# Will this change to a Trainium2 kernel pass its check?

The kernel runs 3 model parts in a row (aimv2, helium, llama1b) on the 8 cores of one Trainium2 chip. It is written with Tile and Bass and kept as a source tree under src/, which a build step joins into one file. The check builds it, runs it in the instruction-level simulator with the race detector on, and compares the outputs with a reference. The source before the change passes.

## The change

~~~diff
--- a/src/aimv2/close.py
+++ b/src/aimv2/close.py
@@ -1,6 +1,6 @@
 from concourse import mybir
 from src.aimv2 import config, output
-from src.common import consts, pe
+from src.common import consts, evac, pe
 ALU = mybir.AluOpType
 ACT = mybir.ActivationFunctionType
 def reduce(nc, A, L, R, h, p):
@@ -30,10 +30,11 @@
                                     start=True, stop=True)
         n[c] = bank, L.pe.up(last)
     for c, (bank, at) in n.items():
-        L.pe.hold(nc.vector, at)
-        at = L.dve.up(nc.vector.tensor_copy(out=A[f"a_rows{h}"][:, 0, c * 512:(c + 1) * 512], in_=A.f32(bank)[0:32, :]))
-        R.free(bank, L.dve)
-    L.dve.hold(nc.vector, at)
+        L.pe.hold(nc.vector if c else nc.scalar, at)
+        evac.copy(nc, L, "dve" if c else "act", A[f"a_rows{h}"][:, 0, c * 512:(c + 1) * 512], A.f32(bank)[0:32, :])
+        R.free(bank, L.dve if c else L.act)
+    L.act.hold(nc.vector, L.act.n)
+    L.dve.hold(nc.vector, L.dve.n)
     L.dve.up(nc.vector.tensor_copy(out=A[f"a_rows{h}"][:, 1, :], in_=A[f"a_rows{h}"][:, 0, :]))
-    L.dve.last(A[f"a_rows{h}"])
+    L.ends(A, act=f"a_rows{h}", dve=f"a_rows{h}")
 
--- a/src/aimv2/stages.py
+++ b/src/aimv2/stages.py
@@ -5,7 +5,6 @@
 from src.common import norms, pe
 from src.helium import angles, fold
 from src.helium import loads as h_loads
-from src.llama1b import cache
 from src.llama1b import loads as l_loads
 def attention(K):
     with K.section("aimv2_attention") as (nc, A, L, W, R):
@@ -31,8 +30,7 @@
             s = projection.project(nc, A, L, R, g, n)
             if g == 0:
                 L.pe.hold(nc.sync, A.ready["a_mixS", 0][1])
-                for name in ("q", "k"):
-                    h_loads.raw(nc, A, W, K.ins, name)
+                h_loads.raw(nc, A, W, K.ins, "q")
         pe.warm(nc, A, L, 2)
         n = projection.factor(nc, A, L, R, A["a_sq"], A["a_rs"][:, :], s, 1024, config.EPS)
         for h in range(2):
@@ -55,8 +53,6 @@
         hidden.down(nc, A, L, R, h, p, 0)
         if h == 0:
             fold.chunks(nc, A, L, W, "k", range(4 * p, 4 * p + 4))
-        else:
-            cache.pairs(nc, A, L, W, "K", p)
         L.ends(A, pe=f"a_wd a_hid{h}")
     send(K, h, p)
 def first_up(K):
@@ -65,8 +61,8 @@
             hidden.up(nc, A, L, R, h, m)
             if m == 1:
                 L.pe.hold(nc.sync, L.pe.n)
-                h_loads.raw(nc, A, W, K.ins, "v")
-                h_loads.output(nc, A, W, K.ins)
+                for name in ("k", "v"):
+                    h_loads.raw(nc, A, W, K.ins, name)
         L.ends(A, pe="a_wg a_wu a_hmT0 a_hmT1", act="a_sil0 a_sil1", dve="a_sil1 a_hid1")
 def second_up(K):
     with K.section("aimv2_up1") as (nc, A, L, W, R):
@@ -74,13 +70,17 @@
             hidden.up(nc, A, L, R, 1, m)
             if m == 1:
                 L.pe.hold(nc.sync, L.pe.n)
-                l_loads.cache(nc, A, W, K.ins, "K")
+                h_loads.output(nc, A, W, K.ins)
             fold.chunks(nc, A, L, W, "v", range(4 * m - 4, 4 * m))
         nc.scalar.preload_act_table_set(norms.TABLES)
         for p in range(2):
             s = closing.reduce(nc, A, L, R, 0, p)
         pe.warm(nc, A, L, 2)
         closing.norm(nc, A, L, R, 0, s)
+        L.dve.hold(nc.sync, L.dve.n)
+        l_loads.side(nc, A, W, K.ins, "v")
+        l_loads.side(nc, A, W, K.ins, "k")
+        l_loads.weights(nc, A, W, K.ins)
         L.ends(A, pe="a_wg a_wu a_hmT1 a_rp00 a_rp01 a_sq0 ones consts", act="a_sil1 a_y0 a_sq0 a_rs0 eps",
                dve="a_y0 a_rs0 a_x1")
     K.X.move(K.A["a_uT0"][:, :, :, :], K.A["a_u0"][:, :, :], repeat="R p k t -> S p R k t")
@@ -89,8 +89,7 @@
         for p in range(2):
             s = closing.reduce(nc, A, L, R, 1, p)
         L.pe.hold(nc.sync, L.pe.n)
-        l_loads.side(nc, A, W, K.ins, "v")
-        l_loads.side(nc, A, W, K.ins, "k")
+        l_loads.cache(nc, A, W, K.ins, "K")
         closing.norm(nc, A, L, R, 1, s)
         L.ends(A, pe="a_rp10 a_rp11 a_sq1 ones consts", act="a_y1 a_sq1 a_rs1 eps", dve="a_y1 a_rs1 a_x1")
     K.X.move(K.A["a_uT1"][:, :, :, :], K.A["a_u1"][:, :, :], repeat="R p k t -> S p R k t")
--- a/src/common/layout.py
+++ b/src/common/layout.py
@@ -1,14 +1,12 @@
 REGIONS = (
-    (("a_x", "a_hs", "a_hT", "a_wq", "a_wk", "a_wv", "a_qT", "a_kT", "a_v", "a_p", "a_pT", "a_mixT"),
-     ("a_yp00", "a_yp01", "a_yp10", "a_yp11", "a_sil0", "a_sil1", "a_hid0", "a_hid1", "l_K2", "l_V", "l_w")),
-    (("a_wo",),
-     ("l_KT", "l_wo")),
+    (("a_x", "a_hs", "a_hT", "a_wq", "a_wk", "a_wv", "a_qT", "a_kT", "a_v", "a_mixT"),
+     ("a_sil0", "a_sil1", "a_hid0", "a_hid1", "l_K2", "l_V", "l_w")),
+    (("a_p",), ("a_yp00", "a_yp01"), ("a_rows0",)),
+    (("a_pT",), ("a_yp10", "a_yp11"), ("a_rows1",)),
+    (("a_wo",), ("l_KT", "l_wo")),
     (("h_wq", "h_wk", "h_wv"),
      ("h_qb", "h_t2", "h_qr", "h_p0", "h_p1", "h_p2", "l_wk", "l_pT", "l_dg", "l_vx", "l_M", "l_kn", "l_a", "l_b")),
-    (("l_K",),
-     ("h_pT0", "h_pT1", "h_pT2", "l_p", "a_rows0")),
-    (("a_wg", "a_wu", "a_wd"),
-     ("l_V2", "l_yp", "l_qk", "l_v", "a_rows1"),
-     ("l_y2",)),
+    (("l_K",), ("h_pT0", "h_pT1", "h_pT2", "l_p")),
+    (("a_wg", "a_wu", "a_wd"), ("l_V2", "l_yp", "l_qk", "l_v"), ("l_y2",)),
 )
 
--- a/src/helium/stages.py
+++ b/src/helium/stages.py
@@ -30,7 +30,7 @@
     with K.section("helium_scout") as (nc, A, L, W, R):
         projection.scout(nc, A, L, R)
         L.pe.hold(nc.sync, L.pe.n)
-        l_loads.weights(nc, A, W, K.ins)
+        l_loads.cache(nc, A, W, K.ins, "V")
     K.X.move(K.A["h_x3A"][:, :, :, :], K.A["h_x3"][:, :, :], repeat="R p n t -> S p R n t")
 def output(K, i):
     with K.section(f"helium_output{i}") as (nc, A, L, W, R):
--- a/src/llama1b/stages.py
+++ b/src/llama1b/stages.py
@@ -8,9 +8,13 @@
 def constants(K):
     with K.section("llama1b_constants") as (nc, A, L, W, R):
         cache.constants(nc, A, L)
-def keys(K, pairs):
+def pairs(K):
+    with K.section("llama1b_pairs") as (nc, A, L, W, R):
+        for c in range(2):
+            cache.pairs(nc, A, L, W, "K", c)
+def keys(K, which):
     with K.section("llama1b_keys") as (nc, A, L, W, R):
-        for a in pairs:
+        for a in which:
             cache.turn(nc, A, L, R, a, "dve" if a % 2 else "act", 0)
 def values(K):
     with K.section("llama1b_values") as (nc, A, L, W, R):
@@ -25,7 +29,6 @@
     with K.section("llama1b_gain") as (nc, A, L, W, R):
         projections.gain(nc, A, L)
         L.dve.hold(nc.sync, 1)
-        loads.cache(nc, A, W, K.ins, "V")
         loads.output(nc, A, W, K.ins)
 def project(K):
     with K.section("llama1b_project") as (nc, A, L, W, R):
--- a/src/schedule.py
+++ b/src/schedule.py
@@ -17,41 +17,44 @@
         aimv2.second_up(K)
         aimv2.down(K, 1, 0)
         aimv2.down(K, 1, 1)
+        aimv2.rows(K, 0)
         helium.project(K, 0)
         helium.turn(K, 0)
         aimv2.close(K)
         helium.weights(K, 0)
-        llama.keys(K, range(0, 4))
-        aimv2.rows(K, 0)
         helium.mix(K, 0)
         llama.merge(K)
-        llama.keys(K, range(4, 8))
+        llama.pairs(K)
         aimv2.rows(K, 1)
+        llama.keys(K, range(0, 4))
         helium.scout(K)
         helium.send(K, 0)
         helium.project(K, 1)
         llama.gain(K)
         helium.turn(K, 1)
+        llama.project(K)
         aimv2.result(K, 0)
         aimv2.result(K, 1)
-        llama.project(K)
+        llama.keys(K, range(4, 8))
         helium.weights(K, 1)
+        llama.weights(K)
         helium.weights(K, 2)
-        llama.weights(K)
         helium.mix(K, 1)
         llama.values(K)
         llama.mix(K)
         helium.mix(K, 2)
+        store(K, outs[0][:, :].rearrange("(i p) n -> p i n", p=128), K.A["a_y0A"][:, :, :])
         llama.output(K)
         for i in range(3):
             helium.output(K, i)
+            if i:
+                store_block(K, outs, i - 1)
         llama.total(K)
-        results(K, outs)
-def results(K, outs):
-    nc, A = K.nc, K.A
+        store_block(K, outs, 2)
+        store(K, outs[2][:, :], K.A["l_y2"][:, :])
+def store(K, out, src):
     with K.tc.If(K.pid == 0):
-        nc.sync.dma_start(out=outs[0][:, :].rearrange("(i p) n -> p i n", p=128), in_=A["a_y0A"][:, :, :])
-        for i in range(3):
-            nc.sync.dma_start(out=outs[1][i * 128:(i + 1) * 128, :], in_=A[f"h_y1A{i}"][:, :, :].rearrange("p r n -> p (r n)"))
-        nc.sync.dma_start(out=outs[2][:, :], in_=A["l_y2"][:, :])
+        K.nc.sync.dma_start(out=out, in_=src)
+def store_block(K, outs, i):
+    store(K, outs[1][i * 128:(i + 1) * 128, :], K.A[f"h_y1A{i}"][:, :, :].rearrange("p r n -> p (r n)"))
 
~~~

## Review

The change moves loads, stores, tile regions and stage order across several files. Which files make up src?

~~~text
$ wc -l src/*
    1 src/NAME
   38 src/aimv2/attend.py
   38 src/aimv2/close.py
   26 src/aimv2/config.py
   52 src/aimv2/front.py
   32 src/aimv2/loads.py
   43 src/aimv2/mlp.py
   35 src/aimv2/norm.py
   53 src/aimv2/output.py
   25 src/aimv2/qkv.py
  109 src/aimv2/stages.py
  206 src/build.py
   35 src/common/arena.py
   31 src/common/consts.py
    3 src/common/dtypes.py
    7 src/common/evac.py
   31 src/common/exchange.py
   30 src/common/kit.py
   34 src/common/lanes.py
   13 src/common/layout.py
   21 src/common/norms.py
   17 src/common/pe.py
   15 src/common/ring.py
   14 src/common/softmax.py
   23 src/common/stream.py
   16 src/helium/angles.py
   58 src/helium/attend.py
   17 src/helium/config.py
   21 src/helium/fold.py
   16 src/helium/loads.py
   24 src/helium/output.py
   29 src/helium/qkv.py
   25 src/helium/rope.py
   39 src/helium/stages.py
   33 src/llama1b/cache.py
   14 src/llama1b/config.py
   20 src/llama1b/loads.py
   32 src/llama1b/mix.py
   37 src/llama1b/output.py
   24 src/llama1b/project.py
   48 src/llama1b/rope.py
   36 src/llama1b/scores.py
   49 src/llama1b/stages.py
   14 src/main.py
   56 src/schedule.py
 1540 total
~~~

The listing gave arena.py and lanes.py under src/common. How does arena.py place tiles in the regions of layout.py?

~~~text
$ cat -n src/common/arena.py | sed -n '1,35p'
1	from src.common import layout
2	from src.common.dtypes import BF, F32
3	BASE = 16512
4	def width(shape, dtype):
5	    n = 2 if dtype == BF else 4
6	    for s in shape[1:]:
7	        n *= s
8	    return (n + 31) // 32 * 32
9	class Arena:
10	    def __init__(self, nc):
11	        self.nc, self.end, self.t, self.ready = nc, BASE, {}, {}
12	        self.banks = [nc.alloc_psum_tensor(f"bank{i}", (128, 512), F32) for i in range(8)]
13	    def place(self, name, shape, dtype=BF):
14	        t = self.nc.alloc_sbuf_tensor_at(name, tuple(shape), dtype, offset=self.end)
15	        self.end += width(shape, dtype)
16	        self.t[name] = t
17	        return t
18	    def plan(self, *tables):
19	        todo = {name: (shape, dtype) for table in tables for name, shape, dtype in table}
20	        for generations in layout.REGIONS:
21	            start = top = self.end
22	            for names in generations:
23	                self.end = start
24	                for name in names:
25	                    self.place(name, *todo.pop(name))
26	                top = max(top, self.end)
27	            self.end = top
28	        for name, (shape, dtype) in todo.items():
29	            self.place(name, shape, dtype)
30	    def __getitem__(self, name):
31	        return self.t[name]
32	    def f32(self, b):
33	        return self.banks[b][:, :]
34	    def bf16(self, b):
35	        return self.banks[b][:, :].bitcast(BF)
~~~

The listing gave lanes.py with 34 lines under src/common. What do hold, up, last, ends and n do in it, and which counts do they use?

~~~text
$ cat -n src/common/lanes.py | sed -n '1,34p'
1	from contextlib import contextmanager
2	class Lane:
3	    def __init__(self, home, name):
4	        self.home, self.sem, self.n, self.seen = home, home.tc.alloc_semaphore(name), 0, {}
5	    def up(self, ins, by=1):
6	        ins.then_inc(self.sem, by)
7	        self.n += by
8	        return self.n
9	    def hold(self, engine, n):
10	        if n > self.seen.get(engine.engine, 0):
11	            engine.wait_ge(self.sem, n)
12	            self.seen[engine.engine] = n
13	    def last(self, *tensors):
14	        self.home.done.setdefault((self.sem, self.n), []).extend(t[:] for t in tensors)
15	class Lanes:
16	    def __init__(self, tc, loads):
17	        self.tc, self.done = tc, None
18	        self.pe, self.act, self.dve, self.pool = (Lane(self, n) for n in ("pe", "act", "dve", "pool"))
19	        self.loads = [Lane(self, f"load{i}") for i in range(loads)]
20	    def ends(self, A, **names):
21	        for lane, text in names.items():
22	            getattr(self, lane).last(*(A[name] for name in text.split()))
23	    @contextmanager
24	    def section(self, name):
25	        lanes = [self.pe, self.act, self.dve, self.pool, *self.loads]
26	        for lane in lanes:
27	            lane.n, lane.seen = 0, {}
28	        self.done = {}
29	        with self.tc.tile_critical(name=name, done=self.done):
30	            yield
31	            for lane in lanes:
32	                if lane.n:
33	                    self.done.setdefault((lane.sem, lane.n), [])
34	        self.done = None
~~~

What do the lines of cache.py, one of the short files of llama1b, hold in holds, ups and lasts?

~~~text
$ grep -rnE . src/llama1b/cache.py
1:from src.common import consts, evac, pe
2:def constants(nc, A, L):
3:    L.pool.up(nc.gpsimd.memset(A["l_Q"][:, :], 0.0))
4:    L.pool.up(nc.gpsimd.memset(A["l_ones"][:, :], 1.0))
5:    L.pool.last(A["l_Q"], A["l_ones"])
6:def angles(nc, A, L, W):
7:    W.hold(nc.gpsimd, ("l_cs", 0), ("l_cs", 1))
8:    for c in range(2):
9:        L.pool.up(nc.gpsimd.tensor_copy(out=A["l_cos"][:, c, :], in_=A["l_cs"][:, 0, :]))
10:        L.pool.up(nc.gpsimd.tensor_scalar_mul(A["l_sin"][:, c, :], A["l_cs"][:, 1, :], 1.0 if c else -1.0))
11:    L.pool.last(A["l_cs"], A["l_cos"], A["l_sin"])
12:def merge(nc, A, L, which):
13:    at = 256 if which == "k" else 320
14:    evac.copy(nc, L, "act", A["l_w"][:, :, at:at + 64], A["l_w" + which][:, :, :])
15:    L.act.last(A["l_w"], A["l_w" + which])
16:def pairs(nc, A, L, W, which, c):
17:    W.hold(nc.vector, ("l_" + which, c))
18:    src = A["l_" + which][:, 8 * c:8 * c + 8, :, :].rearrange("p (a two) j e -> p a two j e", two=2)
19:    n = L.dve.up(nc.vector.tensor_copy(out=A[f"l_{which}2"][:, 4 * c:4 * c + 4, :, :, :].rearrange("p a j two e -> p a two j e"), in_=src))
20:    L.dve.last(A["l_" + which], A[f"l_{which}2"])
21:    return n
22:def turn(nc, A, L, R, a, on, at):
23:    L.dve.hold(nc.tensor, at)
24:    bank = R.take(nc.tensor)
25:    out = A.f32(bank)
26:    n = L.pe.up(pe.turn(nc, [out[:, j * 128:(j + 1) * 128] for j in range(4)],
27:                        [A["l_K2"][:, a, j, :, :].rearrange("p two e -> p (two e)") for j in range(4)], consts.get(A, "ident")))
28:    lane = L.dve if on == "dve" else L.act
29:    L.pe.hold(nc.vector if on == "dve" else nc.scalar, n)
30:    evac.copy(nc, L, on, A["l_KT"][:, a, :], out)
31:    R.free(bank, lane)
32:    lane.last(A["l_KT"])
33:    L.pe.last(A["l_K2"], A["consts"])
~~~

arena.py overlays generations from one start offset, lanes.py resets counts per section and passes a done table to tile_critical. Hazards to check: shared bytes in the new regions, lost waits on a_rows. Which pages of docs describe done, the ordering between critical sections, and overlapping raw SBUF tensors?

~~~text
$ grep -rnE 'tile_critical.*done|done=|`done`|alloc_sbuf_tensor_at|manual_schedule' docs
(library or docs, not printed)
~~~

The grep pointed to 02-tile.md lines 118 to 160 for done and aliases. What rules do lines 116 to 182 state for waits into a section and for aliases?

~~~text
$ cat -n docs/trainium-docs/programming-models/02-tile.md | sed -n '116,186p'
(library or docs, not printed)
~~~

The page says that, for sections with done=, Tile treats two tensors that alloc_sbuf_tensor_at placed on shared bytes under different names as aliases (not a tensor whose handle the kernel builds itself), and that where a body begins or ends, and in code beyond the bodies, it orders accesses to such a pair as if they overlapped in a single tensor, also where their bytes differ; inside a body the kernel orders the instructions. New hazard: l_K is loaded before helium.weights 0 and helium.mix 0 and read after them. Which function of helium/attend.py writes h_pT0, h_p0 and others of those regions?

~~~text
$ cat -n src/helium/attend.py | sed -n '1,58p'
1	from concourse import mybir
2	from src.common import consts, evac, pe
3	ALU = mybir.AluOpType
4	ACT = mybir.ActivationFunctionType
5	X = mybir.AxisListType.X
6	def scores(nc, A, L, R, i, at):
7	    L.dve.hold(nc.tensor, at)
8	    n, tok, out = (i + 1) * 128, slice(i * 128, (i + 1) * 128), []
9	    for h in range(2):
10	        bank = R.take(nc.tensor)
11	        s = A.f32(bank)
12	        nc.tensor.matmul(s[:, 0:n], A["h_qr"][:, 1 + h, tok], A["h_qr"][:, 0, 0:n], start=True, stop=False)
13	        last = nc.tensor.matmul(s[:, tok], consts.get(A, "ident"), consts.get(A, "mask"), start=False, stop=True)
14	        out.append((bank, L.pe.up(last)))
15	    return out
16	def weights(nc, A, L, R, i, banks):
17	    n, st, e = (i + 1) * 128, A[f"h_stat{i}"], []
18	    for h, (bank, at) in enumerate(banks):
19	        s = A.f32(bank)[:, 0:n]
20	        L.pe.hold(nc.vector, at)
21	        m = L.dve.up(nc.vector.tensor_reduce(out=st[:, 0, h:h + 1], in_=s, axis=X, op=ALU.max, negate=True))
22	        L.dve.last(A.banks[bank])
23	        L.dve.hold(nc.scalar, m)
24	        e.append(L.act.up(nc.scalar.activation(out=A[f"h_p{i}"][:, h, :], in_=s, func=ACT.Exp, bias=st[:, 0, h:h + 1],
25	                                               accum_out=st[:, 1, h:h + 1])))
26	        R.free(bank, L.act)
27	    L.act.hold(nc.vector, e[1])
28	    r = L.dve.up(nc.vector.reciprocal(out=st[:, 2, :], in_=st[:, 1, :]))
29	    L.dve.hold(nc.vector, r)
30	    for h in range(2):
31	        p = A[f"h_p{i}"][:, h, :]
32	        n = L.dve.up(nc.vector.tensor_scalar(out=p, in0=p, scalar1=st[:, 2, h:h + 1], scalar2=None, op0=ALU.mult))
33	    return n
34	def turn(nc, A, L, R, i, at):
35	    L.dve.hold(nc.tensor, at)
36	    m, out = 2 * (i + 1), A[f"h_pT{i}"][:, :, :, :].rearrange("p j h t -> p (j h t)")
37	    for a in range(0, m, 4):
38	        blocks, bank = range(a, min(a + 4, m)), R.take(nc.tensor)
39	        n = L.pe.up(pe.turn(nc, [A.f32(bank)[:, (c - a) * 128:(c - a + 1) * 128] for c in blocks],
40	                            [A[f"h_p{i}"][:, c % 2, (c // 2) * 128:(c // 2) * 128 + 128] for c in blocks], consts.get(A, "ident")))
41	        on = "dve" if a else "act"
42	        L.pe.hold(nc.vector if a else nc.scalar, n)
43	        evac.copy(nc, L, on, out[:, a * 128:blocks[-1] * 128 + 128], A.f32(bank)[:, 0:len(blocks) * 128])
44	        R.free(bank, L.dve if a else L.act)
45	    return L.act.n, L.dve.n
46	def mix(nc, A, L, R, i, at, scout):
47	    L.act.hold(nc.tensor, at[0])
48	    L.dve.hold(nc.tensor, at[1])
49	    bank = R.take(nc.tensor)
50	    out = A.f32(bank)[:, 0:256].rearrange("p (h t) -> p h t", h=2)
51	    n = L.pe.up(pe.group(nc, out, ((A["h_v"][:, j, :], A[f"h_pT{i}"][:, j, :, :]) for j in range(i + 1))))
52	    L.pe.hold(nc.vector, n)
53	    if scout:
54	        L.dve.up(nc.vector.tensor_copy(out=A["h_scout"][:, :, :], in_=out[:, :, 1:32:2]))
55	        L.dve.last(A["h_scout"])
56	    L.dve.up(nc.vector.tensor_copy(out=A[f"h_mix{i}"][:, :, :], in_=out))
57	    R.free(bank, L.dve)
58	    L.dve.last(A[f"h_mix{i}"])
~~~

attend.py shows the writers of h_pT0; the stage order must be tied to it. Which section of helium/stages.py calls each of these functions?

~~~text
$ cat -n src/helium/stages.py | sed -n '1,39p'
1	from src.helium import attend as attention
2	from src.helium import output as projection
3	from src.helium import qkv, rope
4	from src.llama1b import loads as l_loads
5	def project(K, p):
6	    with K.section(f"helium_qkv{p}") as (nc, A, L, W, R):
7	        for first in (0, 2):
8	            qkv.pair(nc, A, L, R, p, first, "dve" if first else "act")
9	        L.ends(A, pe=f"a_uT{p} h_fq h_fk h_fv", act="h_qb", dve="h_qb")
10	def turn(K, p):
11	    with K.section(f"helium_rope{p}") as (nc, A, L, W, R):
12	        rope.turn(nc, A, L, R, p, (0, 0))
13	        qkv.values(nc, A, L, R, p, 0)
14	        L.ends(A, pe="h_qb consts", act="h_v", dve="h_qb h_t2 h_qr h_csT")
15	def weights(K, i):
16	    with K.section(f"helium_weights{i}") as (nc, A, L, W, R):
17	        attention.weights(nc, A, L, R, i, attention.scores(nc, A, L, R, i, 0))
18	        L.ends(A, pe="h_qr consts", act=f"h_p{i} h_stat{i}", dve=f"h_p{i} h_stat{i}")
19	def mix(K, i):
20	    with K.section(f"helium_mix{i}") as (nc, A, L, W, R):
21	        attention.mix(nc, A, L, R, i, attention.turn(nc, A, L, R, i, 0), i == 0)
22	        L.ends(A, pe=f"h_p{i} h_v h_pT{i} consts", act=f"h_pT{i}", dve=f"h_pT{i}")
23	    if i == 0:
24	        K.X.move(K.A["h_scoutA"][:, :, :, :], K.A["h_scout"][:, :, :], repeat="R p h t -> S p R h t")
25	    else:
26	        send(K, i)
27	def send(K, i):
28	    K.X.move(K.A[f"h_mixA{i}"][:, :, :, :], K.A[f"h_mix{i}"][:, :, :], repeat="R p h t -> S p R h t")
29	def scout(K):
30	    with K.section("helium_scout") as (nc, A, L, W, R):
31	        projection.scout(nc, A, L, R)
32	        L.pe.hold(nc.sync, L.pe.n)
33	        l_loads.weights(nc, A, W, K.ins)
34	    K.X.move(K.A["h_x3A"][:, :, :, :], K.A["h_x3"][:, :, :], repeat="R p n t -> S p R n t")
35	def output(K, i):
36	    with K.section(f"helium_output{i}") as (nc, A, L, W, R):
37	        projection.block(nc, A, L, R, i)
38	    y1 = K.A[f"h_y1A{i}"]
39	    K.X.to_first(y1[:, :, :], lambda r: [(y1[:, r, :], K.A[f"h_y1{i}"][:, :])])
~~~

helium/attend.py line 36 and line 43 show turn writing h_pT, and helium/stages.py line 21 calls it in mix; in the new order mix 0 precedes llama.pairs. The sizes of the tiles decide overlap and total memory. Which shapes do the tables give to the tiles of all three parts?

~~~text
$ grep -rnE '\("[ahl]_?[A-Za-z0-9_]*", \(|\(f"[ahl]_[^"]*", \(|"(ones|eps|consts)", \(' src
src/aimv2/config.py:7:    ("a_x", (128, 4, 1024), BF), ("a_xr", (64, 1024), BF), ("a_g2", (128, 2, 8), BF), ("a_g", (128, 2, 8), F32),
src/aimv2/config.py:8:    ("a_wq", (128, 8, 128), BF), ("a_wk", (128, 8, 128), BF), ("a_wv", (128, 8, 128), BF),
src/aimv2/config.py:9:    ("a_wo", (128, 8, 1024), BF), ("a_wg", (128, 8, 352), BF), ("a_wu", (128, 8, 352), BF), ("a_wd", (128, 3, 1024), BF),
src/aimv2/config.py:10:    ("a_ss", (128, 8), F32), ("a_junk", (128, 1024), BF), ("a_hs", (128, 4, 1024), BF), ("a_hT", (128, 8, 512), BF),
src/aimv2/config.py:11:    ("a_qT", (128, 512), BF), ("a_kT", (128, 512), BF), ("a_v", (128, 4, 128), BF),
src/aimv2/config.py:12:    ("a_stat", (128, 4, 3), F32), ("a_p", (128, 4, 512), BF), ("a_pT", (128, 4, 512), BF),
src/aimv2/config.py:13:    ("a_mixT", (128, 512), BF), ("a_mixS", (128, 8, 64), BF),
src/aimv2/config.py:14:    ("a_xrT", (128, 8, 64), BF), ("a_x1", (128, 8, 64), F32), ("a_sq", (128, 8, 64), BF), ("a_xg", (128, 8, 64), F32),
src/aimv2/config.py:15:    ("a_rs", (128, 64), F32),
src/aimv2/config.py:19:        (f"a_hm{_h}", (128, 8, 32), BF), (f"a_hmT{_h}", (128, 8, 8, 32), BF),
src/aimv2/config.py:20:        (f"a_sil{_h}", (128, 3, 256), BF), (f"a_hid{_h}", (128, 3, 256), BF),
src/aimv2/config.py:21:        (f"a_y{_h}", (128, 8, 32), BF), (f"a_sq{_h}", (128, 8, 32), BF), (f"a_rs{_h}", (128, 32), F32),
src/aimv2/config.py:22:        (f"a_u{_h}", (128, 8, 16 + 16 * _h), BF), (f"a_uT{_h}", (128, 8, 8, 16 + 16 * _h), BF), (f"a_rows{_h}", (32, 2, 1024), BF),
src/aimv2/config.py:25:        TENSORS += [(f"a_yp{_h}{_p}", (128, 8, 4, 32), BF), (f"a_rp{_h}{_p}", (128, 8, 4, 32), BF)]
src/aimv2/config.py:26:TENSORS += [("a_y0A", (128, 4, 1024), BF)]
src/common/consts.py:11:TENSORS = [("consts", (128, TOTAL), BF), ("ones", (128, 128), BF), ("eps", (128, 2), F32)]
src/llama1b/config.py:6:    ("l_w", (128, 16, 384), BF), ("l_wk", (128, 16, 64), BF), ("l_wv", (128, 16, 64), BF), ("l_wo", (128, 2, 2048), BF),
src/llama1b/config.py:7:    ("l_g", (128, 16), BF), ("l_cs", (16, 2, 32), BF), ("l_cos", (16, 2, 32), F32), ("l_sin", (16, 2, 32), F32),
src/llama1b/config.py:8:    ("l_K", (128, 16, 4, 64), BF), ("l_V", (128, 16, 4, 64), BF), ("l_K2", (128, 8, 4, 2, 64), BF), ("l_V2", (128, 8, 4, 2, 64), BF),
src/llama1b/config.py:9:    ("l_KT", (128, 8, 512), BF), ("l_h", (128, 16, 16), BF), ("l_sq", (128, 16, 16), F32), ("l_s16", (128, 16), F32),
src/llama1b/config.py:10:    ("l_ones", (128, 1), F32), ("l_rs", (16, 1), F32), ("l_a", (16, 5, 2, 32), F32), ("l_b", (16, 5, 2, 32), F32),
src/llama1b/config.py:11:    ("l_qk", (16, 5, 64), BF), ("l_v", (16, 64), BF), ("l_Q", (128, 8 * PITCH), BF), ("l_kn", (128, 8), BF),
src/llama1b/config.py:12:    ("l_vx", (64, 2, 64), BF), ("l_stat", (64, 8), F32), ("l_p", (64, 512), BF), ("l_pT", (128, 4, 64), BF),
src/llama1b/config.py:13:    ("l_dg", (64, 64), BF), ("l_M", (128, 2, 16), BF), ("l_yp", (16, 2048), BF), ("l_rp", (128, 2048), BF), ("l_y2", (16, 2048), BF),
src/helium/config.py:5:    ("h_wq", (128, 2, 8, 256), BF), ("h_wk", (128, 2, 8, 128), BF), ("h_wv", (128, 2, 8, 128), BF), ("h_wo", (128, 16, 256), BF),
src/helium/config.py:6:    ("h_g2", (128, 2, 8), BF), ("h_g", (128, 2, 2, 8), F32),
src/helium/config.py:7:    ("h_fq", (128, 8, 256), BF), ("h_fk", (128, 8, 128), BF), ("h_fv", (128, 8, 128), BF),
src/helium/config.py:8:    ("h_cs", (128, 2, 3, 64), BF), ("h_cs2", (128, 2, 3, 64, 2), BF), ("h_csT", (128, 2, 384), BF),
src/helium/config.py:9:    ("h_qb", (128, 4, 384), BF), ("h_t2", (128, 3, 384), BF), ("h_qr", (128, 3, 384), BF),
src/helium/config.py:10:    ("h_v", (128, 3, 128), BF), ("h_x20", (128, 1, 256), BF), ("h_x21", (128, 2, 256), BF),
src/helium/config.py:11:    ("h_scout", (128, 2, 16), BF), ("h_scoutA", (128, 8, 2, 16), BF), ("h_x3", (128, 2, 16), BF), ("h_x3A", (128, 8, 2, 16), BF),
src/helium/config.py:15:    TENSORS += [(f"h_stat{_i}", (128, 3, 2), F32), (f"h_p{_i}", (128, 2, _n), BF), (f"h_pT{_i}", (128, _i + 1, 2, 128), BF),
src/helium/config.py:16:                (f"h_mix{_i}", (128, 2, 128), BF), (f"h_mixA{_i}", (128, 8, 2, 128), BF),
src/helium/config.py:17:                (f"h_y1{_i}", (128, 256), BF), (f"h_y1A{_i}", (128, 8, 256), BF)]
~~~

The printed shapes give l_K 16*4*64*2 = 8192 bytes and h_pT0 2*128*2 = 512 bytes, both first in their generation at one start, so helium.mix 0 overwrites l_K bytes before llama.pairs. Which library lines tell whether such a read is reported as another tensor's bytes?

~~~text
$ grep -rnE 'another tensor|stale (read|data|byte)|overwritten by|read of .*(uninit|unwritten)|clobbered|other tensor'"'"'s|different tensor' lib/concourse
(library or docs, not printed)
~~~

The grep pointed to line 462 of lib/concourse/bass_interp_rust.pyi, which speaks of unwritten bytes or another tensor's raising. What is this simulator option, and is it on by default?

~~~text
$ cat -n lib/concourse/bass_interp_rust.pyi | sed -n '445,475p'
(library or docs, not printed)
~~~

Lines 461 to 463 answered: by default the option is on, and reading unwritten bytes, or bytes that another tensor wrote last, raises. The changed copy in close.py rows on ACT and DVE is still open. What does evac.copy increment and record for its lane?

~~~text
$ cat -n src/common/evac.py | sed -n '1,7p'
1	from concourse import mybir
2	COPY = mybir.ActivationFunctionType.Copy
3	def copy(nc, L, on, out, in_, scale=1.0):
4	    if on == "act":
5	        return L.act.up(nc.scalar.activation(out=out, in_=in_, func=COPY, scale=scale))
6	    assert scale == 1.0
7	    return L.dve.up(nc.vector.tensor_copy(out=out, in_=in_))
~~~

evac.copy answered: it raises the act or dve lane, and rows holds both counts before its last copy. l_K is read by cache.pairs, and h_pT0 is written in attend.py. Does the simulator stop at llama.pairs on bytes that helium.mix 0 has written?

## Verdict

1. The change loads l_K in aimv2.close and reads it in a new section, llama.pairs, placed after helium.mix(K, 0). Before, aimv2_up1 loaded l_K, and aimv2.down(1, p) read it through cache.pairs, ahead of mix 0.
2. layout.py still overlays l_K with h_pT0, h_pT1, h_pT2 and l_p. arena.py 20-25 starts both generations at one offset. l_K takes 16*4*64*2 = 8192 bytes, h_pT0 1*2*128*2 = 512, so h_pT0 covers batch 0 of l_K.
3. helium.mix 0 calls attend.turn, whose ACT copy fills h_pT0 (attend.py 36-43). The later cache.pairs with c = 0 reads l_K batches 0 to 7 on DVE.
4. In the kernel's order the load comes first, then the h_pT0 write, then the l_K read; waits that keep this order also keep the overwrite. ShadowMemory, with check_uninitialized_reads at its default of True, raises on a read of bytes that another tensor wrote last.
5. Closed: region 0 was 43008 bytes, and regions 0 to 2 now take 34816 + 4096 + 4096 = 43008. rows holds both act and dve counts before its last copy.
6. The l_K read weighs most and likely fires.

Forecast: bad read.

## The check

~~~text
tile_stack_aimv2_helium_llama1b.py: 43 modules, 1382 lines
E   concourse.bass_interp.WorkerFailure: Worker process crashed during simulation: 1 (exit code 1), 2 (exit code 1), 3 (exit code 1), 4 (exit code 1), 5 (exit code 1), 6 (exit code 1), 7 (exit code 1), 8 (exit code 1)
E   Worker 1 raised RuntimeError: Attempt to read data for sbuf tensor timed_kernel/l_K_139 (id: 51) accessed memory that's potentially conflicting with
E     - timed_kernel/h_pT0_140 (debug: Some(OpDebugInfo(OpDebugInfoData { op_name: None, tensorizer_id: None, filename: Some("tile_stack_aimv2_helium_llama1b.py"), lineno: Some(684), bass_funcname: Some("common_arena__Arena.place"), kernel_name: Some("test_tile_stack_aimv2_helium_llama1b:timed_kernel"), 
E    [len(self.mem_ids) = 141]
E   caused by RuntimeError: in instruction I-1462: OpDebugInfo(OpDebugInfoData { op_name: None, tensorizer_id: None, filename: Some("tile_stack_aimv2_helium_llama1b.py"), lineno: Some(1058), bass_funcname: Some("llama1b_cache__pairs"), kernel_name: Some("test_tile_stack_aimv2_helium_llama1b:timed_kernel"), 
E   (The other workers' errors are in this exception's `raised`, and on stderr.)
1 failed
~~~

## Finding the cause

The run stopped as llama1b_cache pairs read l_K bytes last written through h_pT0. Placing llama.pairs before helium.mix 0 would read l_K first. How do lines 15 to 52 of the changed schedule stand?

~~~text
$ cat -n src/schedule.py | sed -n '15,60p'
15	        aimv2.down(K, 0, 0)
16	        aimv2.down(K, 0, 1)
17	        aimv2.second_up(K)
18	        aimv2.down(K, 1, 0)
19	        aimv2.down(K, 1, 1)
20	        aimv2.rows(K, 0)
21	        helium.project(K, 0)
22	        helium.turn(K, 0)
23	        aimv2.close(K)
24	        helium.weights(K, 0)
25	        helium.mix(K, 0)
26	        llama.merge(K)
27	        llama.pairs(K)
28	        aimv2.rows(K, 1)
29	        llama.keys(K, range(0, 4))
30	        helium.scout(K)
31	        helium.send(K, 0)
32	        helium.project(K, 1)
33	        llama.gain(K)
34	        helium.turn(K, 1)
35	        llama.project(K)
36	        aimv2.result(K, 0)
37	        aimv2.result(K, 1)
38	        llama.keys(K, range(4, 8))
39	        helium.weights(K, 1)
40	        llama.weights(K)
41	        helium.weights(K, 2)
42	        helium.mix(K, 1)
43	        llama.values(K)
44	        llama.mix(K)
45	        helium.mix(K, 2)
46	        store(K, outs[0][:, :].rearrange("(i p) n -> p i n", p=128), K.A["a_y0A"][:, :, :])
47	        llama.output(K)
48	        for i in range(3):
49	            helium.output(K, i)
50	            if i:
51	                store_block(K, outs, i - 1)
52	        llama.total(K)
53	        store_block(K, outs, 2)
54	        store(K, outs[2][:, :], K.A["l_y2"][:, :])
55	def store(K, out, src):
56	    with K.tc.If(K.pid == 0):
57	        K.nc.sync.dma_start(out=out, in_=src)
58	def store_block(K, outs, i):
59	    store(K, outs[1][i * 128:(i + 1) * 128, :], K.A[f"h_y1A{i}"][:, :, :].rearrange("p r n -> p (r n)"))
~~~

Which section of llama1b/stages.py reads l_K, through cache.pairs, in the changed source?

~~~text
$ cat -n src/llama1b/stages.py | sed -n '1,53p'
1	from src.common import pe
2	from src.llama1b import cache, loads
3	from src.llama1b import mix as mixing
4	from src.llama1b import output as projection
5	from src.llama1b import project as projections
6	from src.llama1b import rope
7	from src.llama1b import scores as scoring
8	def constants(K):
9	    with K.section("llama1b_constants") as (nc, A, L, W, R):
10	        cache.constants(nc, A, L)
11	def pairs(K):
12	    with K.section("llama1b_pairs") as (nc, A, L, W, R):
13	        for c in range(2):
14	            cache.pairs(nc, A, L, W, "K", c)
15	def keys(K, which):
16	    with K.section("llama1b_keys") as (nc, A, L, W, R):
17	        for a in which:
18	            cache.turn(nc, A, L, R, a, "dve" if a % 2 else "act", 0)
19	def values(K):
20	    with K.section("llama1b_values") as (nc, A, L, W, R):
21	        for c in range(2):
22	            cache.pairs(nc, A, L, W, "V", c)
23	def merge(K):
24	    with K.section("llama1b_merge") as (nc, A, L, W, R):
25	        cache.angles(nc, A, L, W)
26	        for which in ("k", "v"):
27	            cache.merge(nc, A, L, which)
28	def gain(K):
29	    with K.section("llama1b_gain") as (nc, A, L, W, R):
30	        projections.gain(nc, A, L)
31	        L.dve.hold(nc.sync, 1)
32	        loads.output(nc, A, W, K.ins)
33	def project(K):
34	    with K.section("llama1b_project") as (nc, A, L, W, R):
35	        at = projections.run(nc, A, L, R)
36	        pe.warm(nc, A, L, 7)
37	        n = rope.turn(nc, A, L, R, *at)
38	        rope.place(nc, A, L, R, n)
39	def weights(K):
40	    with K.section("llama1b_weights") as (nc, A, L, W, R):
41	        new, old, n = scoring.run(nc, A, L, R, 0)
42	        scoring.weights(nc, A, L, R, new, old, n)
43	def mix(K):
44	    with K.section("llama1b_mix") as (nc, A, L, W, R):
45	        mixing.run(nc, A, L, R, mixing.turn(nc, A, L, R, 0), 0)
46	def output(K):
47	    with K.section("llama1b_output") as (nc, A, L, W, R):
48	        projection.parts(nc, A, L, R, 0)
49	    K.X.to_first(K.A["l_rp"][:, :], lambda r: [(K.A["l_rp"][16 * r:16 * r + 16, :], K.A["l_yp"][:, :])])
50	def total(K):
51	    with K.section("llama1b_total") as (nc, A, L, W, R):
52	        projection.total(nc, A, L, R, projection.residual(nc, A, L, R))
~~~

The lines answered: schedule.py runs helium.mix(K, 0) at line 25 and llama.pairs(K) at line 27, and the section at llama1b/stages.py lines 11 to 14 reads l_K on DVE, through cache.pairs. Does the kernel pass when llama.pairs stands ahead of helium.mix 0, with loads, stores and regions left as changed?

The message names a read of l_K that meets bytes of h_pT0, in pairs of llama1b/cache.py. layout.py puts l_K in one region with the generation h_pT0, h_pT1, h_pT2, l_p, so h_pT0's 512 bytes lie on the start of l_K. Order of events: aimv2.close (schedule.py line 23) loads l_K, helium.mix(K, 0) (line 25) copies into h_pT0 through turn of helium/attend.py, then llama.pairs (line 27) reads l_K. The message shows that the read came after the overwrite. The change set it off by taking cache.pairs out of aimv2.down(1, p) and placing llama.pairs behind helium.mix(K, 0). Before that, l_K was read before mix 0 wrote h_pT0.

~~~diff
--- a/src/schedule.py
+++ b/src/schedule.py
@@ -22,9 +22,9 @@
         helium.turn(K, 0)
         aimv2.close(K)
         helium.weights(K, 0)
+        llama.pairs(K)
         helium.mix(K, 0)
         llama.merge(K)
-        llama.pairs(K)
         aimv2.rows(K, 1)
         llama.keys(K, range(0, 4))
         helium.scout(K)
~~~

The read of l_K then precedes the first write of h_pT0, and Tile makes that write wait for it as an alias. The check likely passes; the moved stores in tc.If arms remain the part read least closely.

~~~text
tile_stack_aimv2_helium_llama1b.py: 43 modules, 1382 lines
Relative error of output 0 in the simulator: 3.955e-03
Relative error of output 1 in the simulator: 6.541e-03
Relative error of output 2 in the simulator: 7.869e-03
1 passed
~~~

The fix was run again with one part left out at a time (lines of the changed kernel):
- src/schedule.py:25: needed; without it: E   concourse.bass_interp.WorkerFailure: Worker process crashed during simulation: 1 (exit code 1), 2 (exit code 1), 3 (exit code 1), 4 (exit code 1), 5 (exit code 1), 6 (exit code 1), 7 (exit code 1)
- src/schedule.py:27: needed; without it: E   concourse.bass_interp.WorkerFailure: Worker process crashed during simulation: 1 (exit code 1), 2 (exit code 1), 3 (exit code 1), 5 (exit code 1), 6 (exit code 1), 7 (exit code 1), 8 (exit code 1)

## Why

In src/common/layout.py, l_K shares a region with the generation that begins with h_pT0, and src/common/arena.py starts both at one offset. The change loads l_K in aimv2.close, lets helium.mix(K, 0) write h_pT0 through turn in src/helium/attend.py, and then reads l_K in llama.pairs. The run of the changed kernel stopped in pairs of src/llama1b/cache.py, where the read of l_K conflicted with h_pT0. With llama.pairs moved ahead of helium.mix(K, 0) and nothing else altered, the check passed; the partial reruns print worker crashes without their messages, so they do not show the same cause.

In these runs, reading l_K after helium.mix(K, 0) had written h_pT0 failed, while the source before the change and the version that passed both placed the l_K reads ahead of that stage.

Read before the verdict: src/common/arena.py:1-35, src/common/lanes.py:1-34, docs/trainium-docs/programming-models/02-tile.md:116-186, src/helium/attend.py:1-58, src/helium/stages.py:1-39, lib/concourse/bass_interp_rust.pyi:445-475, src/common/evac.py:1-7.
